# Will this change to a Trainium2 kernel pass its check?

The kernel runs 3 model parts in a row (pe, gru, lumina) on the 8 cores of one Trainium2 chip. It is written with Tile and Bass and kept as a source tree under src/, which a build step joins into one file. The check builds it, runs it in the instruction-level simulator with the race detector on, and compares the outputs with a reference. The source before the change passes.

## The change

~~~diff
--- a/src/common/banks.py
+++ b/src/common/banks.py
@@ -23,13 +23,14 @@
     ("state", (5, 6), "down", "gru", ()),
     ("warm_gru", (7,), "gru", "gru", ()),
     ("shift", (7, 3), "gru", "gru", ("gate_z", "warm_gru")),
-    ("late", (1, 3), "gru", "gru_out", ("gate_rx", "gate_z", "shift")),
+    ("angles", (1,), "gru", "gru", ("gate_rx",)),
+    ("late", (1, 3), "gru", "gru_out", ("gate_rx", "gate_z", "shift", "angles")),
     ("norm_x", (0, 2), "gru_out", "l_in", ()),
     ("rows1_late", (5,), "gru_out", "l_in", ()),
-    ("angles", (7,), "l_in", "l_in", ()),
+    ("early", (3,), "l_in", "l_in", ()),
+    ("rows1_early", (4,), "l_in", "l_in", ()),
     ("pack", (0, 1, 2), "l_qkv", "l_qkv", ()),
     ("mean", (3, 4, 5), "l_qkv", "l_qkv", ()),
-    ("rows1_early", (3, 4), "l_qkv", "l_qkv", ("mean",)),
     ("l_v", (6, 7), "l_qkv", "l_qkv", ()),
     ("l_score", (0, 1, 2), "l_att", "l_att", ()),
     ("l_max", (3, 4, 5), "l_att", "l_att", ()),
--- a/src/common/rope.py
+++ b/src/common/rope.py
@@ -3,6 +3,8 @@
     def __init__(self, wide, bank):
         self.wide, self.bank, self.turned, self.copied = wide, bank, 0, 0
     def add(self, k, jobs):
+        self.spread(k, jobs)()
+    def spread(self, k, jobs):
         nc, sb = k.nc, k.sb
         k.pool.after(k.pe, self.turned)
         for i, (angles, _) in enumerate(jobs):
@@ -10,6 +12,9 @@
             for h in range(2):
                 src = angles.unsqueeze(3).broadcast_to([P, n, 32, 2])
                 spread = k.pool.mark(nc.gpsimd.tensor_copy(self.wide[:, 4 * i : 4 * i + n, h], src))
+        return lambda: self.turn(k, jobs, spread)
+    def turn(self, k, jobs, spread):
+        nc, sb = k.nc, k.sb
         k.pe.after(k.pool, spread)
         k.pe.after(k.act, self.copied)
         ps = sb.bank_bf(self.bank)
@@ -22,6 +27,7 @@
         for i, (angles, out) in enumerate(jobs):
             cols = ps[:, 4 * i * P : (4 * i + angles.shape[1]) * P]
             self.copied = k.act.mark(nc.scalar.copy(out, cols.rearrange("p (t c b) -> p t c b", c=8, b=16)))
+        return self.copied
 class Turn:
     turned = sin = done = None
 def rotate(k, raw, raw_mark, n, cos, sin, bank, bank_free, t1, t2, outs):
--- a/src/gru/layer.py
+++ b/src/gru/layer.py
@@ -2,9 +2,9 @@
 from src.common.lines import Batch
 from src.common.warm import warm
 from src.gru import load, output, state, steps
-def prefetch(k):
+def prefetch(k, between):
     up = k.up_done
-    for items, mark in ((load.input_weights(k), up[0]), (load.recurrent_weights(k), up[3]), (load.output_weights(k), up[5])):
+    for items, mark in ((load.input_weights(k), up[0]), (load.recurrent_weights(k), up[3]), (between, up[7]), (load.output_weights(k), up[7])):
         for key, out, in_ in items:
             k.stream.push(key, out, in_, [(k.pe, mark)])
 def small_loads(k, free):
@@ -20,21 +20,21 @@
         if c == 0:
             state.first(self.k, self.g, self.small, self.blank)
         self.last = mark
-def run(k, entry, start, fold):
+def run(k, entry, start, fold, angles):
     g, late = entry.g, output.Output(k, 2, 1, banks.of("late"))
     def seed():
         k.pe.after(k.act, fold.rows)
         warm(k, banks.of("warm_gru"), 2)
         late.seed()
-    fills = {s: fold.scale for s in range(1, 5)} | {5: fold.keep_shift}
-    steps.run(k, g, entry.last, {0: start, 4: fold.shift, 5: seed}, fills)
+    def beside(parts):
+        return lambda: [part() for part in parts]
+    fills = {s: fold.scale for s in range(5)} | {5: fold.keep_shift}
+    steps.run(k, g, entry.last, {0: start, 4: beside((angles, fold.shift)), 5: seed}, fills)
     tables.use(k, tables.ATTENTION)
     return g, late
-def early_rows(k, g):
-    sb, (bank, bank_rows) = k.sb, banks.of("rows1_early")
-    early = output.Output(k, 0, 2, (bank,))
-    early.seed()
-    k.act.after(k.pe, early.add(g, 0))
-    mark = k.act.mark(k.nc.scalar.copy(sb.g_yT[:, :, :], early.banks[0]))
-    return k.act, output.rows(k, sb.g_yT[:, :, :], (k.act, mark), bank_rows, sb.g_y1[:, 0], k.act)
+def early(k, g):
+    part = output.Output(k, 0, 2, (banks.of("early"),))
+    part.seed()
+    k.act.after(k.pe, part.add(g, 0))
+    return k.act, k.act.mark(k.nc.scalar.copy(k.sb.g_yT[:, :, :], part.banks[0]))
 
--- a/src/gru/steps.py
+++ b/src/gru/steps.py
@@ -70,11 +70,11 @@
         zh, new = gates(k, g, s, products(k, g, s), fills.get(s, lambda: None))
         if s % 2 == 0 and s + 2 < STEPS:
             pieces = pair_pieces(k, s // 2 + 1)
+        if s in calls:
+            calls[s]()
         ahead, behind = FILL[s % 2]
         for call in pieces[:ahead]:
             call()
-        if s in calls:
-            calls[s]()
         state.turn(k, g, s + 1, zh, new, lambda: state.old(k, sb.g_zh[:, :]))
         for call in pieces[ahead : ahead + behind]:
             call()
--- a/src/lumina/enter.py
+++ b/src/lumina/enter.py
@@ -4,7 +4,7 @@
 from src.lumina import load
 from src.lumina.config import EPS, GRU_WIDTH, OWN, XC
 BANK_ANGLES, BANKS_NORM = banks.of("angles"), banks.of("norm_x")
-def norm_and_send(k, g, late):
+def norm_and_send(k, g, late, idle):
     nc, sb = k.nc, k.sb
     parts, n = [], OWN
     for i in range(2):
@@ -15,6 +15,7 @@
     row = lambda ap: ap.unsqueeze(1).broadcast_to([P, XC, n])
     k.dve.after(k.pe, norm.sums(k, parts, BANKS_NORM[0], n))
     k.dve.after(k.dve, x)
+    idle()
     mean = row(sb.bank(BANKS_NORM[0])[:, 0:n])
     centred = k.dve.mark(nc.vector.scalar_tensor_tensor(out=sb.l_cx[:, :, :], in0=mean, scalar=-1.0 / GRU_WIDTH, in1=sb.l_xT[:, :, :], op0=ALU.mult, op1=ALU.add))
     k.act.after(k.dve, centred)
@@ -23,23 +24,24 @@
     root = norm.root(k, BANKS_NORM[1], n, total, GRU_WIDTH, consts.eps(k, EPS), sb.l_rx[:, 1], sb.l_rx[:, 0])
     k.dve.after(k.act, root)
     k.dve.after(k.dve, centred)
-    k.pool.after(k.dve, k.dve.mark(nc.vector.tensor_mul(sb.l_nT[:, :, :], sb.l_cx[:, :, :], row(sb.l_rx[:, 0]))))
+    normed = k.dve.mark(nc.vector.tensor_mul(sb.l_nT[:, :, :], sb.l_cx[:, :, :], row(sb.l_rx[:, 0])))
+    k.pool.after(k.dve, normed)
     k.x.gather("nall", sb.l_nall[:, :, :, :].rearrange("p r c t -> p r (c t)"), sb.l_nT[:, :, :].rearrange("p c t -> p (c t)"), (k.pool, "mod"))
-    return x
+    return x, ((k.act, root), (k.dve, normed))
 def load_angles(k):
     batch = Batch(k.tc, "l_angles")
-    k.pool.after(k.pe, k.down_done)
     load.angles(k, batch)
     return batch
-def tables(k, batch):
+def spread_angles(k, batch):
     sb = k.sb
     batch.done(k.pool)
+    k.pool.after(k.pe, k.down_done)
     angles = rope.Tables(sb.l_angx, BANK_ANGLES)
-    angles.add(k, [(sb.l_angn[:, i], out[:, :].rearrange("p (c s b) -> p s c b", s=2, b=16)) for i, out in enumerate((sb.l_cosT, sb.l_sinT))])
-    return angles.copied
+    return angles.spread(k, [(sb.l_angn[:, i], out[:, :].rearrange("p (c s b) -> p s c b", s=2, b=16)) for i, out in enumerate((sb.l_cosT, sb.l_sinT))])
 def blank(k):
     nc, sb = k.nc, k.sb
     k.pool.after(k.pe, k.down_done)
+    k.pool.after(k.pool, k.pool.n)
     nc.gpsimd.memset(sb.l_qa[64:128, :, :], 0.0)
     k.pool.chain(nc.gpsimd.memset(sb.l_ka[64:128, :, :], 1.0))
     return k.pool.mark(nc.gpsimd.memset(sb.l_va[:, :, :, :], 1.0))
--- a/src/lumina/fold.py
+++ b/src/lumina/fold.py
@@ -5,7 +5,7 @@
 PARTS = ((0, 384), (384, 192))
 class Fold:
     def __init__(self, k):
-        self.k, self.scaled, self.folded, self.rows = k, [], [], 0
+        self.k, self.scaled, self.folded, self.rows = k, [], {}, 0
         sb = k.sb
         self.first = (sb.l_f0, sb.l_f1, sb.l_f2, sb.l_f3, sb.l_f4, sb.l_f5)
     def ready(self, line):
@@ -35,13 +35,14 @@
     def weights(self):
         k, sb = self.k, self.k.sb
         k.dve.after(k.pe, self.shifted)
-        for c in range(XC):
-            k.dve.after(k.act, self.scaled[c])
-            w = sb.l_w_qkv
-            inst = k.nc.vector.scalar_tensor_tensor(
-                out=w[:, c], in0=w[:, c + XC], scalar=sb.l_g1[:, c + XC : c + XC + 1], in1=self.first[c][:, :], op0=ALU.mult, op1=ALU.add
-            )
-            self.folded.append(k.dve.mark(inst))
+        for part, (at, n) in enumerate(PARTS):
+            for c in range(XC):
+                k.dve.after(k.act, self.scaled[c])
+                w = sb.l_w_qkv[:, :, at : at + n]
+                inst = k.nc.vector.scalar_tensor_tensor(
+                    out=w[:, c], in0=w[:, c + XC], scalar=sb.l_g1[:, c + XC : c + XC + 1], in1=self.first[c][:, at : at + n], op0=ALU.mult, op1=ALU.add
+                )
+                self.folded[part, c] = k.dve.mark(inst)
     def seed(self, out, at, n, turned):
         k, sb = self.k, self.k.sb
         k.pe.after(k.act, self.rows)
--- a/src/lumina/layer.py
+++ b/src/lumina/layer.py
@@ -1,6 +1,6 @@
-from src.lumina import attention, enter, load, output, project
+from src.lumina import attention, enter, load, output
 def prefetch_early(k):
-    for key, out, in_ in load.projection_weights(k):
+    for key, out, in_ in load.output_weights(k):
         k.stream.push(key, out, in_, [(k.pe, k.up_done[7])])
 def prefetch_late(k):
     for key, pieces in load.mlp_weights(k):
@@ -8,10 +8,10 @@
 class Angles:
     def __init__(self, k):
         self.batch, self.mark = enter.load_angles(k), None
-    def make(self, k):
-        self.mark = enter.tables(k, self.batch)
-def project_heads(k, fold, angles, ones):
-    return project.run(k, fold, angles, ones)
+    def spread(self, k):
+        self.turn = enter.spread_angles(k, self.batch)
+    def make(self):
+        self.mark = self.turn()
 def weigh_heads(k, turns, v):
     output.partials(k, attention.run(k, turns, v))
 def middle(k, x):
--- a/src/lumina/load.py
+++ b/src/lumina/load.py
@@ -4,10 +4,10 @@
     ins, sb = k.ins, k.sb
     q, key, v = rows(k, "lumina_w_q"), rows(k, "lumina_w_k"), rows(k, "lumina_w_v")
     parts = ((0, q[:, :, 0:128]), (128, key[:, :, 0:128]), (256, q[:, :, 128:192]), (320, key[:, :, 128:192]), (384, v))
-    loads = [(f"l_qkv{i}", sb.l_w_qkv[:, :, at : at + src.shape[2]], src) for i, (at, src) in enumerate(parts)]
-    loads.append(("l_w_o0", sb.l_w_o[:, 0], ins["lumina_w_o"][0:128, :]))
-    loads.append(("l_w_o1", sb.l_w_o[0:64, 1], ins["lumina_w_o"][128:192, :]))
-    return loads
+    return [(f"l_qkv{i}", sb.l_w_qkv[:, :, at : at + src.shape[2]], src) for i, (at, src) in enumerate(parts)]
+def output_weights(k):
+    w, sb = k.ins["lumina_w_o"], k.sb
+    return [("l_w_o0", sb.l_w_o[:, 0], w[0:128, :]), ("l_w_o1", sb.l_w_o[0:64, 1], w[128:192, :])]
 def mod_weights(k):
     sb, src = k.sb, rows(k, "lumina_w_mod")
     parts = ((sb.l_w_mod1, 768, 256), (sb.l_w_mod0, 0, 640), (sb.l_w_mod2, 640, 128), (sb.l_w_mod3, 1024, 128))
--- a/src/lumina/plan.py
+++ b/src/lumina/plan.py
@@ -35,7 +35,7 @@
     ("l_f5", W0 + 19968, (P, 576), F32, "gru", "l_in"),
     ("l_xT", L1, (P, 6, 32), BF, "l_in", "l_wo"),
     ("l_angx", W0 + 84480, (P, 8, 2, 32, 2), BF, "gru", "l_in"),
-    ("l_angn", W0 + 86528, (P, 2, 2, 32), BF, "gru", "l_in"),
+    ("l_angn", L0 + 7424, (P, 2, 2, 32), BF, "up", "l_in"),
     ("l_cosT", W0 + 86784, (P, 256), BF, "gru", "l_qkv"),
     ("l_sinT", W0 + 87296, (P, 256), BF, "gru", "l_qkv"),
     ("l_recv", V0, (P, 8, 384), BF, "l_in", "l_down"),
--- a/src/lumina/project.py
+++ b/src/lumina/project.py
@@ -9,16 +9,16 @@
         ("lumina_gk", [(low, sb.l_ka[0:64, 0]), (high, sb.l_ka[0:64, 1])]),
         ("lumina_gqk", [(low, sb.l_qa[0:64, 2]), (high, sb.l_ka[0:64, 2])]),
     )
-def seed(k, fold):
-    for i in range(3):
+def seed(k, fold, tiles):
+    for i in range(3) if 0 in tiles else ():
         fold.seed(k.sb.bank(BANKS[i])[:, 0:TOKENS], i * P, P, True)
-    for t in range(2):
+    for t in tiles:
         fold.seed(k.sb.bank(BANKS_V[t])[:, 0:192], 384, 192, False)
 def product(k, i, fold):
     nc, sb = k.nc, k.sb
     ps = sb.bank(BANKS[i])[:, 0:TOKENS]
     for c in range(XC):
-        k.pe.after(k.dve, fold.folded[c])
+        k.pe.after(k.dve, fold.folded[0, c])
         inst = nc.tensor.matmul(ps, lhsT=sb.l_w_qkv[:, c, i * P : (i + 1) * P], rhs=sb.l_nall[:, :, c], start=False, stop=(c == XC - 1), skip_group_check=True)
     raw = k.pe.mark(inst)
     k.act.after(k.pe, raw)
@@ -32,10 +32,11 @@
     k.dve.after(k.pe, raw)
     k.dve.after(k.act, m)
     return k.dve.mark(nc.vector.scalar_tensor_tensor(out=sb.l_qg[:, i], in0=sb.bank(BANKS[i])[:, 0:TOKENS], scalar=vectors.col(k, gain), in1=sb.l_rs[:, i], op0=ALU.mult, op1=ALU.mult))
-def values(k, t):
+def values(k, fold, t):
     nc, sb = k.nc, k.sb
     ps = sb.bank(BANKS_V[t])[:, 0:192]
     for c in range(XC):
+        k.pe.after(k.dve, fold.folded[1, c])
         for i in range(4):
             rows = ps[32 * i : 32 * i + 32]
             inst = nc.tensor.matmul(rows, lhsT=sb.l_nall[:, 4 * t + i, c], rhs=sb.l_w_qkv[:, c, 384:576], start=False, stop=(c == XC - 1), skip_group_check=True)
@@ -48,8 +49,6 @@
     sb = k.sb
     raws, squares, turns = {}, {}, {}
     plan = packs(sb)
-    k.pe.after(k.act, tables)
-    seed(k, fold)
     k.x.arrived(k.pe, "nall")
     raws[0], squares[0] = product(k, 0, fold)
     raws[1], squares[1] = product(k, 1, fold)
@@ -57,11 +56,11 @@
     raws[2], squares[2] = product(k, 2, fold)
     normed[1] = head_norm(k, 1, raws[1], squares[1], plan[1][0])
     k.act.after(k.pool, ones)
-    values(k, 0)
+    values(k, fold, 0)
     normed[2] = head_norm(k, 2, raws[2], squares[2], plan[2][0])
     for i in range(3):
         if i == 1:
-            v = values(k, 1)
+            v = values(k, fold, 1)
         k.dve.after(k.act, tables)
         turns[i] = rope.rotate(k, sb.l_qg[:, i], (k.dve, normed[i]), TOKENS, sb.l_cosT[:, :], sb.l_sinT[:, :], BANKS[i], (k.dve, normed[i]), sb.l_t1[:, i], sb.l_t2[:, i], plan[i][1])
     return turns, v
--- a/src/pe/layer.py
+++ b/src/pe/layer.py
@@ -58,9 +58,10 @@
     tables.use(k, tables.GATES)
     for line in (k.act, k.dve):
         k.x.departed(line, k.x.sent)
-    gru_layer.prefetch(k)
+    gru_layer.prefetch(k, lumina_load.projection_weights(k))
     lumina_layer.prefetch_early(k)
     k.gains = mod.gains(k)
     entry = gru_layer.Entry(k, gru_layer.small_loads(k, [(k.pe, k.wo_done)]))
-    return mlp.down(k, act, x2_mark, entry.chunk), entry
+    angles = lumina_layer.Angles(k)
+    return mlp.down(k, act, x2_mark, entry.chunk), entry, angles
 
--- a/src/pe/mlp.py
+++ b/src/pe/mlp.py
@@ -46,16 +46,20 @@
         follow(m, y[m])
     k.down_done = k.pe.n
     return y
-def rows(k, y):
-    nc, sb = k.nc, k.sb
-    a, b = sb.bank_bf(BANKS_ROWS[0]), sb.bank_bf(BANKS_ROWS[1])[0:32]
-    for m in range(KC):
-        k.pe.after(k.dve, y[m])
-        nc.tensor.transpose(a[:, m * P : (m + 1) * P], sb.pe_y0[:, m, 0:P], sb.k_ident[:, :])
-        inst = nc.tensor.transpose(b[:, m * P : (m + 1) * P], sb.pe_y0[:, m, P:OWN], sb.k_ident[:, :])
-    turned = k.pe.mark(inst)
-    k.act.after(k.pe, turned)
-    k.dve.after(k.pe, turned)
-    wide = k.act.mark(nc.scalar.copy(sb.pe_y0n[:, 0], a))
-    return wide, k.dve.mark(nc.vector.tensor_copy(sb.pe_y0n[0:32, 1], b))
+class RowsOf:
+    def __init__(self, k, y):
+        self.k, self.y = k, y
+        self.a, self.b = k.sb.bank_bf(BANKS_ROWS[0]), k.sb.bank_bf(BANKS_ROWS[1])[0:32]
+    def turn(self, chunks):
+        k, sb = self.k, self.k.sb
+        for m in chunks:
+            k.pe.after(k.dve, self.y[m])
+            k.nc.tensor.transpose(self.a[:, m * P : (m + 1) * P], sb.pe_y0[:, m, 0:P], sb.k_ident[:, :])
+            inst = k.nc.tensor.transpose(self.b[:, m * P : (m + 1) * P], sb.pe_y0[:, m, P:OWN], sb.k_ident[:, :])
+        self.turned = k.pe.mark(inst)
+    def copy(self):
+        k, sb = self.k, self.k.sb
+        k.act.after(k.pe, self.turned)
+        wide = k.act.mark(k.nc.scalar.copy(sb.pe_y0n[:, 0], self.a))
+        return wide, k.act.mark(k.nc.scalar.copy(sb.pe_y0n[0:32, 1], self.b))
 
--- a/src/schedule.py
+++ b/src/schedule.py
@@ -5,7 +5,7 @@
 from src.common.warm import warm
 from src.gru import layer as gru
 from src.gru.output import rows as rows_of
-from src.lumina import enter, fold, plan
+from src.lumina import enter, fold, plan, project
 from src.lumina import layer as lumina
 from src.lumina import mlp as mlp_of_lumina
 from src.pe import layer as pe
@@ -17,23 +17,29 @@
     sb = k.sb
     y0, y1, y2 = Rows(k, "y0", 160, 1024), Rows(k, "y1", 96, 768), Rows(k, "y2", 32, 1536)
     with passage(k, "trunk", plan.trunk_use(sb.rows), (), (y0, y1)):
-        y, entry = pe.run(k)
-        angles, ones, folded = lumina.Angles(k), enter.blank(k), fold.Fold(k)
-        g, late = gru.run(k, entry, lambda: lumina.prefetch_late(k), folded)
-        x = enter.norm_and_send(k, g, late)
-        folded.scale()
+        y, entry, angles = pe.run(k)
+        angles.spread(k)
+        ones, folded, y0_rows = enter.blank(k), fold.Fold(k), mlp.RowsOf(k, y)
+        g, late = gru.run(k, entry, lambda: lumina.prefetch_late(k), folded, angles.make)
+        x, free = enter.norm_and_send(k, g, late, lambda: y0_rows.turn(range(4)))
         folded.scale()
         folded.weights()
         last = rows_of(k, sb.l_xT[:, :, :], (k.dve, x), banks.of("rows1_late"), sb.g_y1[:, 1], k.act)
-        wide, narrow = mlp.rows(k, y)
-        k.pe.after(k.dve, narrow)
-        angles.make(k)
+        y0_rows.turn(range(4, 8))
+        wide, narrow = y0_rows.copy()
+        for line, mark in free:
+            k.pe.after(line, mark)
+        project.seed(k, folded, (0,))
+        mark = gru.early(k, g)
+        k.pe.after(k.act, narrow)
+        project.seed(k, folded, (1,))
+        early = rows_of(k, sb.g_yT[:, :, :], mark, banks.of("rows1_early"), sb.g_y1[:, 0], k.act)
         k.x.arrived(k.pool, "nall")
         y0.send(k, 0, 128, sb.pe_y0n[:, 0], (k.act, wide))
-        y0.send(k, 128, 32, sb.pe_y0n[0:32, 1], (k.dve, narrow))
-        turns, v = lumina.project_heads(k, folded, angles.mark, ones)
+        y0.send(k, 128, 32, sb.pe_y0n[0:32, 1], (k.act, narrow))
         y1.send(k, 64, 32, sb.g_y1[0:32, 1], (k.act, last))
-        y1.send(k, 0, 64, sb.g_y1[0:64, 0], gru.early_rows(k, g))
+        y1.send(k, 0, 64, sb.g_y1[0:64, 0], (k.act, early))
+        turns, v = project.run(k, folded, angles.mark, ones)
     with passage(k, "heads", plan.HEADS_USE):
         lumina.weigh_heads(k, turns, v)
     with passage(k, "middle", plan.MIDDLE_USE, (y0, y1)):
~~~

## Review

The diff moves the angle load into the up phase, moves banks, reorders weight streams, and splits the folding. This read of src/common/banks.py asks how banks are assigned to stages and which checks the bank table makes.

~~~text
$ cat -n src/common/banks.py | sed -n '1,60p'
1	from src.common.stages import STAGES
2	ROWS = (
3	    ("tile", (0, 1), "start", "qkv", ()),
4	    ("q", (2,), "start", "qkv", ()),
5	    ("k", (3,), "start", "qkv", ()),
6	    ("pair", (4, 5), "start", "qkv", ()),
7	    ("v", (6,), "start", "qkv", ()),
8	    ("spare", (7,), "start", "qkv", ()),
9	    ("max", (0, 1, 2, 3), "qkv", "att", ("tile", "q", "k")),
10	    ("score", (4, 5), "att", "att", ()),
11	    ("out", (6, 7), "att", "att", ()),
12	    ("own", (2, 3), "wo", "wo", ()),
13	    ("wo", (0, 1, 2, 3), "wo", "wo", ("own",)),
14	    ("norm", (4, 5), "wo", "wo", ()),
15	    ("mod", (7,), "wo", "up", ()),
16	    ("warm_wo", (6,), "wo", "wo", ()),
17	    ("up", (0, 1, 2, 3, 6, 7, 4, 5), "up", "up", ("mod",)),
18	    ("down", (0, 1, 2, 3), "down", "down", ()),
19	    ("rows0", (4, 7), "gru_out", "gru_out", ()),
20	    ("gate_rx", (0, 1), "gru", "gru", ()),
21	    ("gate_z", (2, 3), "gru", "gru", ()),
22	    ("gate_h", (4,), "gru", "gru", ()),
23	    ("state", (5, 6), "down", "gru", ()),
24	    ("warm_gru", (7,), "gru", "gru", ()),
25	    ("shift", (7, 3), "gru", "gru", ("gate_z", "warm_gru")),
26	    ("late", (1, 3), "gru", "gru_out", ("gate_rx", "gate_z", "shift")),
27	    ("norm_x", (0, 2), "gru_out", "l_in", ()),
28	    ("rows1_late", (5,), "gru_out", "l_in", ()),
29	    ("angles", (7,), "l_in", "l_in", ()),
30	    ("pack", (0, 1, 2), "l_qkv", "l_qkv", ()),
31	    ("mean", (3, 4, 5), "l_qkv", "l_qkv", ()),
32	    ("rows1_early", (3, 4), "l_qkv", "l_qkv", ("mean",)),
33	    ("l_v", (6, 7), "l_qkv", "l_qkv", ()),
34	    ("l_score", (0, 1, 2), "l_att", "l_att", ()),
35	    ("l_max", (3, 4, 5), "l_att", "l_att", ()),
36	    ("l_out", (3, 4, 5), "l_att", "l_att", ("l_max",)),
37	    ("l_row", (6, 7), "l_att", "l_att", ()),
38	    ("warm_att", (7,), "l_att", "l_att", ("l_row",)),
39	    ("part", (0, 1, 2, 6), "l_wo", "l_wo", ()),
40	    ("sum", (7, 0), "l_wo", "l_wo", ("part",)),
41	    ("l_norm", (3, 4), "l_wo", "l_wo", ()),
42	    ("warm_wo2", (5,), "l_wo", "l_wo", ()),
43	    ("gate", (0, 2), "l_ff", "l_ff", ()),
44	    ("gated", (1, 6), "l_ff", "l_ff", ()),
45	    ("part2", (3, 4, 5, 7), "l_down", "l_down", ()),
46	    ("sum2", (0, 6), "l_down", "l_down", ()),
47	    ("rows2", (1, 2), "l_down", "l_down", ()),
48	)
49	def checked(rows):
50	    stage, table = STAGES.index, {}
51	    for i, (name, banks, first, last, _) in enumerate(rows):
52	        for other, others, a, b, _ in rows[:i]:
53	            meet = stage(first) <= stage(b) and stage(a) <= stage(last) and set(banks) & set(others)
54	            assert not meet or other in rows[i][4], (other, name)
55	        table[name] = banks
56	    return table
57	TABLE = checked(ROWS)
58	def of(name):
59	    banks = TABLE[name]
60	    return banks[0] if len(banks) == 1 else banks
~~~

src/lumina/plan.py is the file of the Lumina memory plan. This read asks where l_angn, l_angx, l_w_qkv and the other tiles lie and over which stages they live.

~~~text
$ cat -n src/lumina/plan.py | sed -n '1,77p'
1	from src.common.names import BF, F32, P
2	from src.pe.plan import A0, W_DN
3	W0 = 68608
4	V0 = 4096
5	L0, L1 = A0, A0 + 29184 + 18048
6	ROWS = (
7	    ("l_w_qkv", W0, (P, 12, 576), BF, "down", "l_qkv"),
8	    ("l_w_o", W0 + 13824, (P, 2, 1536), BF, "down", "l_wo"),
9	    ("l_w_mod0", A0 + 29184, (P, 12, 640), BF, "wo", "wo"),
10	    ("l_w_mod3", A0 + 44544, (P, 12, 128), BF, "wo", "wo"),
11	    ("l_w_mod1", 4096, (P, 12, 256), BF, "att", "wo"),
12	    ("l_w_mod2", A0 + 20736, (P, 12, 128), BF, "wo", "wo"),
13	    ("l_w_gate", W0 + 47616, (P, 12, 512), BF, "gru", "l_ff"),
14	    ("l_w_up", W0 + 59904, (P, 12, 512), BF, "gru", "l_ff"),
15	    ("l_w_down", W0 + 72192, (P, 4, 1536), BF, "gru", "l_down"),
16	    ("l_silu", 3264, (P, 12), BF, "start", "wo"),
17	    ("l_modown", 3296, (P, 9), F32, "start", "gru"),
18	    ("l_mod", 3360, (P, 8, 9), F32, "start", "end"),
19	    ("l_g1", 3648, (P, 12), F32, "start", "end"),
20	    ("l_g2", 3712, (P, 12), F32, "start", "end"),
21	    ("l_th", 3776, (P, 12), F32, "start", "gru"),
22	    ("l_c0", 3872, (P, 12), F32, "start", "gru"),
23	    ("l_nT", L0 + 1536, (P, 6, 32), BF, "l_in", "l_in"),
24	    ("l_cx", L0 + 1920, (P, 6, 32), F32, "l_in", "l_in"),
25	    ("l_sqx", L0 + 2688, (P, 6, 32), BF, "l_in", "l_in"),
26	    ("l_rx", L0 + 3072, (P, 2, 32), F32, "l_in", "l_in"),
27	    ("l_nall", L0 + 7680, (P, 8, 6, 32), BF, "up", "l_qkv"),
28	    ("l_sh", 3936, (P, 12), BF, "start", "end"),
29	    ("l_brow", W0 + 22272, (P, 576), BF, "gru", "l_qkv"),
30	    ("l_f0", L0 + 5120, (P, 576), F32, "gru", "l_in"),
31	    ("l_f1", L0 + 10752, (P, 576), F32, "gru", "l_in"),
32	    ("l_f2", L0 + 13056, (P, 576), F32, "gru", "l_in"),
33	    ("l_f3", L0 + 15360, (P, 576), F32, "gru", "l_in"),
34	    ("l_f4", L0 + 52480, (P, 576), F32, "gru", "l_in"),
35	    ("l_f5", W0 + 19968, (P, 576), F32, "gru", "l_in"),
36	    ("l_xT", L1, (P, 6, 32), BF, "l_in", "l_wo"),
37	    ("l_angx", W0 + 84480, (P, 8, 2, 32, 2), BF, "gru", "l_in"),
38	    ("l_angn", W0 + 86528, (P, 2, 2, 32), BF, "gru", "l_in"),
39	    ("l_cosT", W0 + 86784, (P, 256), BF, "gru", "l_qkv"),
40	    ("l_sinT", W0 + 87296, (P, 256), BF, "gru", "l_qkv"),
41	    ("l_recv", V0, (P, 8, 384), BF, "l_in", "l_down"),
42	    ("l_h2all", V0 + 6144, (P, 8, 12, 32), BF, "l_in", "l_ff"),
43	    ("l_sq", V0 + 18432, (P, 3, 256), BF, "l_qkv", "l_qkv"),
44	    ("l_rs", V0 + 19968, (P, 3, 256), F32, "l_qkv", "l_qkv"),
45	    ("l_ln", V0 + 23040, (P, 3, 256), F32, "l_qkv", "l_qkv"),
46	    ("l_qg", V0 + 26112, (P, 3, 256), BF, "l_qkv", "l_qkv"),
47	    ("l_t1", V0 + 27648, (P, 3, 256), BF, "l_qkv", "l_qkv"),
48	    ("l_t2", V0 + 29184, (P, 3, 256), BF, "l_qkv", "l_qkv"),
49	    ("l_qa", W_DN + 19456, (P, 3, 256), BF, "gru", "l_att"),
50	    ("l_ka", W_DN + 20992, (P, 3, 256), BF, "gru", "l_att"),
51	    ("l_va", W_DN + 22528, (P, 2, 3, 128), BF, "gru", "l_att"),
52	    ("l_PT", V0 + 35328, (P, 3, 2, 256), BF, "l_att", "l_att"),
53	    ("l_lnr", V0 + 38400, (P, 2, 256), F32, "l_att", "l_att"),
54	    ("l_rl", V0 + 40448, (P, 2, 256), F32, "l_att", "l_att"),
55	    ("l_m2", V0 + 42496, (P, 6), BF, "l_att", "l_att"),
56	    ("l_mix", V0 + 42528, (P, 2, 256), BF, "l_att", "l_wo"),
57	    ("l_send", V0 + 43552, (P, 8, 12, 32), BF, "l_wo", "l_down"),
58	    ("l_x2", V0 + 18432, (P, 12, 32), F32, "l_wo", "l_down"),
59	    ("l_x2b", V0 + 19968, (P, 12, 32), BF, "l_wo", "l_wo"),
60	    ("l_c", V0 + 20736, (P, 12, 32), F32, "l_wo", "l_wo"),
61	    ("l_sq2", V0 + 22272, (P, 12, 32), BF, "l_wo", "l_wo"),
62	    ("l_rstd", V0 + 23040, (P, 2, 32), F32, "l_wo", "l_wo"),
63	    ("l_h2", V0 + 23296, (P, 12, 32), BF, "l_wo", "l_wo"),
64	    ("l_hid", V0 + 24064, (P, 4, 256), BF, "l_ff", "l_down"),
65	    ("l_sg", V0 + 26112, (P, 2, 256), F32, "l_ff", "l_ff"),
66	    ("l_c2", V0 + 28160, (P, 12, 32), F32, "l_down", "l_down"),
67	    ("l_y", V0 + 29696, (P, 12, 32), BF, "l_down", "end"),
68	    ("l_yn", V0 + 30464, (32, 1536), BF, "l_down", "end"),
69	)
70	AFTER_TRUNK = ("l_recv", "l_h2all", "l_PT", "l_lnr", "l_rl", "l_m2", "l_mix", "l_send", "l_x2", "l_x2b", "l_c", "l_sq2", "l_rstd", "l_h2", "l_hid", "l_sg", "l_c2", "l_y", "l_yn")
71	def trunk_use(rows):
72	    return [row[0] for row in rows if row[0] not in AFTER_TRUNK]
73	HEADS_USE = ("k_mats", "k_minus", "l_qa", "l_ka", "l_va", "l_m2", "l_PT", "l_lnr", "l_rl", "l_mix", "l_w_o", "l_send", "l_recv")
74	MIDDLE_USE = ("k_mats", "k_eps", "l_mod", "l_g2", "l_recv", "l_x2", "l_xT", "l_x2b", "l_c", "l_sq2", "l_rstd", "l_h2", "l_h2all")
75	TAIL_USE = (
76	    "k_mats", "l_mod", "l_recv", "l_x2", "l_h2all", "l_w_gate", "l_w_up", "l_w_down", "l_sg", "l_hid", "l_send", "l_c2", "l_y", "l_yn",
77	)
~~~

The plan moves l_angn to L0+7424 from stage up, where l_nall starts at L0+7680. This read asks where the trunk issues the prefetches, the angle load and the down product.

~~~text
$ cat -n src/pe/layer.py | sed -n '1,65p'
1	from src.common import banks, consts, tables, vectors
2	from src.common.lines import Batch
3	from src.common.warm import warm
4	from src.gru import layer as gru_layer
5	from src.lumina import layer as lumina_layer
6	from src.lumina import load as lumina_load
7	from src.lumina import mod
8	from src.pe import attention, first, load, mlp, output, project
9	from src.pe.config import TILES
10	class Loads:
11	    def __init__(self, k):
12	        tc = k.tc
13	        self.early, self.late, self.consts, self.qkv = (Batch(tc, n) for n in ("early", "late", "consts", "qkv"))
14	        self.angles, self.own = Batch(tc, "angles"), Batch(tc, "own")
15	        self.x = [Batch(tc, f"x{t}") for t in range(TILES)]
16	def start(k):
17	    loads = Loads(k)
18	    load.x_tiles(k, loads.x)
19	    consts.load(k, loads.consts)
20	    load.projection_weights(k, loads.qkv)
21	    vectors.load_early(k, loads.early)
22	    load.angles(k, loads.angles)
23	    vectors.load_late(k, loads.late)
24	    return loads
25	def run(k):
26	    nc, sb = k.nc, k.sb
27	    loads = start(k)
28	    loads.x[TILES - 1].done(k.sp)
29	    for key, out, in_ in (*load.output_weights(k), *load.up_weights(k), *load.down_weights(k)[:4]):
30	        k.stream.push(key, out, in_)
31	    projected, s = first.run(k, loads)
32	    k.pe.after(k.act, projected.angles)
33	    k.cols = vectors.turn(k, loads.late, project.BANK_SPARE)
34	    silu = mod.condition(k, (k.pool, k.cols))
35	    attention.run(k, projected, s)
36	    k.sp.after(k.dve, projected.turns[2, 0].done)
37	    load.own_rows(k, loads.own)
38	    for key, out, in_ in (*load.down_weights(k)[4:], *lumina_load.mod_weights(k)[:1]):
39	        k.stream.push(key, out, in_)
40	    warm(k, attention.BANKS_SCORE[1], 12)
41	    mod_loads = lumina_load.mod_weights(k)
42	    k.x.arrived(k.sp, "mix2")
43	    for (key, out, in_), free in zip(mod_loads[1:3], ((k.pe, s.weighed[2, 1, 9]), (k.dve, s.divided[2, 1]))):
44	        k.stream.push(key, out, in_, [free])
45	    x_mark = output.own_transposed(k, loads.own, (s.max_ring.read[s.max_ring.count - 1],) * 2)
46	    k.stream.push(*mod_loads[3], [(k.dve, x_mark)])
47	    def idle(i):
48	        if i == 0:
49	            k.pe.after(k.dve, s.divided[2, 1])
50	            mod.columns(k, silu, (6, 7))
51	            warm(k, banks.of("warm_wo"), 4)
52	        else:
53	            k.mod = mod.columns(k, silu, (0, 1, 2, 3, 4, 5, 8))
54	            warm(k, banks.of("warm_wo"), 4)
55	    h2 = output.run(k, x_mark, s, idle)
56	    tables.use(k, tables.GELU)
57	    act, x2_mark = mlp.up(k, h2, (mod.BANK, mod.send(k, k.mod, h2)))
58	    tables.use(k, tables.GATES)
59	    for line in (k.act, k.dve):
60	        k.x.departed(line, k.x.sent)
61	    gru_layer.prefetch(k)
62	    lumina_layer.prefetch_early(k)
63	    k.gains = mod.gains(k)
64	    entry = gru_layer.Entry(k, gru_layer.small_loads(k, [(k.pe, k.wo_done)]))
65	    return mlp.down(k, act, x2_mark, entry.chunk), entry
~~~

The diff rewrites src/gru/steps.py so that the calls run before the pieces. This read asks which readers and writers use banks 1, 3 and 7 around steps 4 and 5.

~~~text
$ cat -n src/gru/steps.py | sed -n '1,80p'
1	from src.common import banks
2	from src.common.names import ACT
3	from src.gru import state
4	from src.gru.config import EACH, FIRST_BLOCK, GROUPS, KC, SEQ, STEPS
5	BANKS_RX, BANKS_Z, BANK_H = banks.of("gate_rx"), banks.of("gate_z"), banks.of("gate_h")
6	GATES = {"r": slice(0, 1), "z": slice(1, 2), "n": slice(2, 3), "r n": slice(0, 3, 2)}
7	FILL = ((5, 1), (7, 1))
8	class Steps:
9	    def __init__(self):
10	        self.heads, self.tails, self.state, self.read, self.added = {}, {}, {}, {}, {}
11	def by_gate(k, lhs, rows, gates, out, start, stop):
12	    cols = GATES[gates]
13	    n = EACH * len(range(3)[cols])
14	    gate = rows.rearrange("p (g n) -> p g n", g=3)
15	    for j in range(GROUPS):
16	        rhs = gate[:, cols, EACH * j : EACH * (j + 1)]
17	        inst = k.nc.tensor.matmul(out[32 * j : 32 * j + 32, 0:n], lhsT=lhs, rhs=rhs, start=start, stop=stop, skip_group_check=True)
18	    return inst
19	def input_pieces(k, pair, gates, out):
20	    sb, x0 = k.sb, SEQ * (FIRST_BLOCK + 2 * pair)
21	    calls = [lambda c=c: by_gate(k, sb.pe_y0[:, c, x0 : x0 + 2 * SEQ], sb.g_w_in[:, c], gates, out, c == 0, False) for c in range(KC)]
22	    return [*calls, lambda: by_gate(k, sb.k_ones[0:1, 0:32], sb.g_b_in[:, :], gates, out, False, True)]
23	def pair_pieces(k, pair):
24	    rx, z = input_pieces(k, pair, "r n", k.sb.bank(BANKS_RX[pair % 2])), input_pieces(k, pair, "z", k.sb.bank(BANKS_Z[pair % 2]))
25	    return [*rx, z[0], z[-1], *z[1:-1]]
26	def of_state(k, g, s, gate, out, start):
27	    for c in range(KC):
28	        k.pe.after(k.act if c < 4 else k.dve, (g.heads if c < 4 else g.tails)[s])
29	        inst = by_gate(k, k.sb.g_hT[:, c, s], k.sb.g_w_back[:, c], gate, out, start and c == 0, c == KC - 1)
30	    return k.pe.mark(inst)
31	def products(k, g, s):
32	    sb, pair = k.sb, s // 2
33	    rx, z, h = sb.bank(BANKS_RX[pair % 2]), sb.bank(BANKS_Z[pair % 2]), sb.bank(BANK_H)
34	    pieces = pair_pieces(k, 0) if s == 0 else []
35	    for call in pieces[: KC + 1]:
36	        call()
37	    for i in range(8):
38	        k.stream.wait(k.pe, f"g_w_back{i}")
39	    marks = [of_state(k, g, s, "r", rx, False), of_state(k, g, s, "n", h, s % 2 == 0)]
40	    for call in pieces[KC + 1 :]:
41	        call()
42	    return [*marks, of_state(k, g, s, "z", z, False)]
43	def gates(k, g, s, marks, fill):
44	    nc, sb = k.nc, k.sb
45	    rx, z, h = sb.bank(BANKS_RX[s // 2 % 2]), sb.bank(BANKS_Z[s // 2 % 2]), sb.bank(BANK_H)
46	    k.act.after(k.pe, marks[0])
47	    sig_r = k.act.mark(nc.scalar.activation(out=sb.g_r[:, :], in_=rx[:, 0:EACH], func=ACT.Sigmoid))
48	    k.dve.after(k.act, sig_r)
49	    k.dve.after(k.pe, marks[1])
50	    k.dve.chain(nc.vector.tensor_mul(sb.g_t[:, :], sb.g_r[:, :], h[:, 0:EACH]))
51	    g.added[s] = k.dve.mark(nc.vector.tensor_add(sb.g_t[:, :], sb.g_t[:, :], rx[:, EACH : 2 * EACH]))
52	    fill()
53	    k.act.after(k.pe, marks[2])
54	    k.act.after(k.dve, g.read.get(s - 1))
55	    sig_z = k.act.mark(nc.scalar.activation(out=sb.g_z[:, :], in_=z[:, 0:EACH], func=ACT.Sigmoid))
56	    k.act.after(k.dve, g.added[s])
57	    tanh = k.act.mark(nc.scalar.activation(out=sb.g_n[:, :], in_=sb.g_t[:, :], func=ACT.Tanh))
58	    k.dve.after(k.act, sig_z)
59	    k.dve.after(k.dve, g.state[s - 1])
60	    zh = k.dve.mark(state.old(k, sb.g_zhb[:, :]))
61	    k.dve.after(k.act, tanh)
62	    return zh, k.dve.mark(state.minus_new(k, sb.g_nub[:, :]))
63	def run(k, g, y_last, calls, fills):
64	    sb = k.sb
65	    for i in range(2):
66	        k.stream.wait(k.pe, f"g_w_in{i}")
67	    k.pe.after(k.dve, y_last)
68	    pieces = []
69	    for s in range(STEPS):
70	        zh, new = gates(k, g, s, products(k, g, s), fills.get(s, lambda: None))
71	        if s % 2 == 0 and s + 2 < STEPS:
72	            pieces = pair_pieces(k, s // 2 + 1)
73	        ahead, behind = FILL[s % 2]
74	        for call in pieces[:ahead]:
75	            call()
76	        if s in calls:
77	            calls[s]()
78	        state.turn(k, g, s + 1, zh, new, lambda: state.old(k, sb.g_zh[:, :]))
79	        for call in pieces[ahead : ahead + behind]:
80	            call()
~~~

The diff splits the folding into two parts with a dictionary of marks. This read asks what scale, shift, keep_shift, seed and weights wait for, and how many scale calls are needed.

~~~text
$ cat -n src/lumina/fold.py | sed -n '1,50p'
1	from src.common import banks
2	from src.common.names import ACT, ALU, P
3	from src.lumina.config import KC, SHIFT_A, XC
4	BANKS_SHIFT = banks.of("shift")
5	PARTS = ((0, 384), (384, 192))
6	class Fold:
7	    def __init__(self, k):
8	        self.k, self.scaled, self.folded, self.rows = k, [], [], 0
9	        sb = k.sb
10	        self.first = (sb.l_f0, sb.l_f1, sb.l_f2, sb.l_f3, sb.l_f4, sb.l_f5)
11	    def ready(self, line):
12	        for i in range(5):
13	            self.k.stream.wait(line, f"l_qkv{i}")
14	        line.after(self.k.dve, self.k.gains)
15	    def scale(self):
16	        k, c = self.k, len(self.scaled)
17	        self.ready(k.act)
18	        inst = k.nc.scalar.activation(out=self.first[c][:, :], in_=k.sb.l_w_qkv[:, c], func=ACT.Copy, scale=k.sb.l_g1[:, c : c + 1])
19	        self.scaled.append(k.act.mark(inst))
20	    def shift(self):
21	        k, sb = self.k, self.k.sb
22	        self.ready(k.pe)
23	        for c in range(KC):
24	            j = c % 4
25	            lhs = sb.l_sh[:, c : c + 1].broadcast_to([P, 32])
26	            for bank, (at, n) in zip(BANKS_SHIFT, PARTS):
27	                out = sb.bank(bank)[32 * j : 32 * j + 32, 0:n]
28	                inst = k.nc.tensor.matmul(out, lhsT=lhs, rhs=sb.l_w_qkv[:, c, at : at + n], start=c < 4, stop=c >= KC - 4, skip_group_check=True)
29	        self.shifted = k.pe.mark(inst)
30	    def keep_shift(self):
31	        k = self.k
32	        k.act.after(k.pe, self.shifted)
33	        for bank, (at, n) in zip(BANKS_SHIFT, PARTS):
34	            self.rows = k.act.mark(k.nc.scalar.copy(k.sb.l_brow[:, at : at + n], k.sb.bank(bank)[:, 0:n]))
35	    def weights(self):
36	        k, sb = self.k, self.k.sb
37	        k.dve.after(k.pe, self.shifted)
38	        for c in range(XC):
39	            k.dve.after(k.act, self.scaled[c])
40	            w = sb.l_w_qkv
41	            inst = k.nc.vector.scalar_tensor_tensor(
42	                out=w[:, c], in0=w[:, c + XC], scalar=sb.l_g1[:, c + XC : c + XC + 1], in1=self.first[c][:, :], op0=ALU.mult, op1=ALU.add
43	            )
44	            self.folded.append(k.dve.mark(inst))
45	    def seed(self, out, at, n, turned):
46	        k, sb = self.k, self.k.sb
47	        k.pe.after(k.act, self.rows)
48	        rows, by = sb.l_brow[:, at : at + n], sb.k_32th[:, :].broadcast_to([P, out.shape[1] if turned else P])
49	        lhs, rhs = (rows, by) if turned else (by, rows)
50	        k.nc.tensor.matmul(out, lhsT=lhs, rhs=rhs, start=True, stop=False, skip_group_check=True)
~~~

The moved tile l_angn lies relative to L0, which is A0, imported by src/lumina/plan.py from src/pe/plan.py. This read asks who else lies at these bytes and over which stages.

~~~text
$ cat -n src/pe/plan.py | sed -n '1,45p'
1	from src.common.names import BF, F32, P
2	W_QKV, W_O, W_UP, W_DN, A0 = 4096, 10240, 26624, 92160, 157696
3	X_TILES = W_DN + 45056
4	DN_HEAD = 16
5	ROWS = (
6	    ("w_qkv", W_QKV, (P, 3, 8, P), BF, "start", "qkv"),
7	    ("w_o", W_O, (P, 8, 1024), BF, "start", "wo"),
8	    ("w_up", W_UP, (P, 8, 8, 512), BF, "start", "up"),
9	    ("w_dn", W_DN, (P, DN_HEAD, 1024), BF, "start", "down"),
10	    ("w_dn_tail", W_DN + DN_HEAD * 2048, (P, 32 - DN_HEAD, 1024), BF, "att", "down"),
11	    ("pe_x", X_TILES, (P, 10, 1024), BF, "start", "qkv"),
12	    ("pe_hT", A0, (P, 8, 1280), BF, "start", "qkv"),
13	    ("pe_hn", W_DN + 32768, (P, 4, 1024), BF, "start", "qkv"),
14	    ("pe_qb", A0 + 24576, (P, 2, 512), BF, "start", "qkv"),
15	    ("pe_t1", A0 + 26624, (P, 2, 512), BF, "start", "qkv"),
16	    ("pe_t2", W_DN + 40960, (P, 2, 512), BF, "start", "qkv"),
17	    ("pe_cvb", A0 + 28672, (P, P), F32, "start", "qkv"),
18	    ("pe_qa", A0 + 29184, (P, 2, 1280), BF, "start", "att"),
19	    ("pe_ka", A0 + 34304, (P, 2, 1280), BF, "start", "att"),
20	    ("pe_va", A0 + 39424, (P, 10, 256), BF, "start", "att"),
21	    ("pe_cosT", A0 + 44544, (P, 1280), BF, "start", "qkv"),
22	    ("pe_sinT", A0 + 47104, (P, 1280), BF, "start", "qkv"),
23	    ("pe_mixall", A0 + 49664, (P, 8, 160), BF, "start", "wo"),
24	    ("v_bqkv", A0 + 53504, (1, 3, P), BF, "start", "qkv"),
25	    ("pe_angn", A0 + 52224, (P, 2, 10, 32), BF, "start", "qkv"),
26	    ("pe_angx", W_DN + 43008, (P, 8, 2, 32, 2), BF, "start", "qkv"),
27	    ("pe_PT0", A0, (P, 10, 512), BF, "att", "att"),
28	    ("pe_PT1", A0 + 10240, (P, 10, 512), BF, "att", "att"),
29	    ("pe_m2", A0 + 20480, (P, 2, 4, 2), F32, "att", "att"),
30	    ("pe_m1", A0 + 20608, (P, 2, 4), BF, "att", "att"),
31	    ("pe_ln", A0 + 20672, (P, 512), F32, "att", "att"),
32	    ("pe_rl", A0 + 22720, (P, 512), F32, "att", "att"),
33	    ("pe_mix", A0 + 24768, (P, 8, 160), BF, "att", "wo"),
34	    ("pe_xo", A0 + 44544, (P, 2, 1024), BF, "att", "att"),
35	    ("pe_xT", A0 + 52224, (P, 8, 160), BF, "att", "wo"),
36	    ("pe_x2", A0, (P, 8, 160), F32, "wo", "down"),
37	    ("pe_x2b", A0 + 5120, (P, 8, 160), BF, "wo", "wo"),
38	    ("pe_c", A0 + 7680, (P, 8, 160), F32, "wo", "wo"),
39	    ("pe_sq", A0 + 12800, (P, 8, 160), BF, "wo", "wo"),
40	    ("pe_h2", A0 + 15360, (P, 8, 160), BF, "wo", "up"),
41	    ("pe_rstd", A0 + 17920, (P, 2, 160), F32, "wo", "wo"),
42	    ("pe_hid", A0 + 29184, (P, 32, 160), BF, "up", "down"),
43	    ("pe_y0", A0 + 19200, (P, 8, 160), BF, "down", "l_in"),
44	    ("pe_y0n", A0 + 21760, (P, 2, 1024), BF, "down", "l_qkv"),
45	)
~~~

The plan showed pe_x2b at A0+5120 to A0+7680 in stage wo. Hazards now named: l_angn at A0+7424 over the bytes of pe_x2b; bank 1 for angles during the GRU; banks 4 and 7 with rows0; the queue of the angle load. This read of src/pe/output.py asks who writes and reads pe_x2b, and where wo_done is set.

~~~text
$ cat -n src/pe/output.py | sed -n '1,48p'
1	from src.common import banks, consts, norm, vectors
2	from src.common.names import ALU, P
3	from src.pe.config import EPS, KC, OWN, WIDTH
4	BANKS, BANKS_OWN, BANKS_NORM = banks.of("wo"), banks.of("own"), banks.of("norm")
5	def own_transposed(k, batch, free):
6	    nc, sb = k.nc, k.sb
7	    batch.done(k.pe)
8	    for half in range(2):
9	        ps = sb.bank_bf(BANKS_OWN[half])[:, 0 : 4 * OWN].rearrange("p (k t) -> p k t", k=4)
10	        k.pe.after(*free[half])
11	        for i in range(4):
12	            c = 4 * half + i
13	            nc.tensor.transpose(ps[:, i, 0:P], sb.pe_xo[:, 0, c * P : (c + 1) * P], sb.k_ident[:, :])
14	            inst = nc.tensor.transpose(ps[:, i, P:OWN], sb.pe_xo[0:32, 1, c * P : (c + 1) * P], sb.k_ident[0:32, 0:32])
15	        k.dve.after(k.pe, k.pe.mark(inst))
16	        mark = k.dve.mark(nc.vector.tensor_copy(sb.pe_xT[:, 4 * half : 4 * half + 4], ps))
17	    return mark
18	def run(k, x_mark, attention, idle):
19	    nc, sb = k.nc, k.sb
20	    bias = sb.v_bols[:, :].unsqueeze(2).broadcast_to([P, KC, OWN])
21	    k.dve.after(k.dve, x_mark)
22	    k.dve.after(k.pool, k.cols)
23	    for h in range(2):
24	        k.dve.after(k.pe, attention.weighed[2, h, 9])
25	    added = k.dve.mark(nc.vector.tensor_tensor(out=sb.pe_x2[:, :, :], in0=sb.pe_xT[:, :, :], in1=bias, op=ALU.add))
26	    for j in range(3):
27	        k.x.arrived(k.pe, f"mix{j}")
28	    for i in range(2):
29	        k.stream.wait(k.pe, f"w_o{i}")
30	    k.pe.after(k.dve, x_mark)
31	    read, parts = {}, []
32	    for m in range(KC):
33	        ps = sb.bank(BANKS[m % 4])[:, 0:OWN]
34	        k.pe.after(k.dve, read.get(m - 4))
35	        for r in range(KC):
36	            inst = nc.tensor.matmul(ps, lhsT=sb.w_o[:, r, m * P : (m + 1) * P], rhs=sb.pe_mixall[:, r], start=(r == 0), stop=(r == KC - 1))
37	        k.dve.after(k.pe, k.pe.mark(inst))
38	        k.dve.after(k.dve, added)
39	        read[m] = k.dve.mark(
40	            nc.vector.scalar_tensor_tensor(out=sb.pe_x2[:, m], in0=ps, scalar=vectors.col(k, "pe_ls_a", m), in1=sb.pe_x2[:, m], op0=ALU.mult, op1=ALU.add)
41	        )
42	        k.act.after(k.dve, read[m])
43	        parts.append((sb.pe_x2b[:, m], k.act, k.act.mark(nc.scalar.copy(sb.pe_x2b[:, m], sb.pe_x2[:, m]))))
44	    k.wo_done = k.pe.n
45	    return norm.feature_norm(
46	        k, sb.pe_x2[:, :, :], read[KC - 1], parts, sb.pe_c[:, :, :], sb.pe_sq[:, :, :], sb.pe_rstd[:, 1], sb.pe_rstd[:, 0], KC, OWN, WIDTH,
47	        consts.eps(k, EPS), BANKS_NORM, sb.pe_h2[:, :, :], lambda i: vectors.col(k, "pe_g_m", i), lambda i: vectors.col(k, "pe_b_m", i), idle,
48	    )
~~~

wo_done is set at src/pe/output.py line 44, before the norm that reads pe_x2b, so that mark alone does not cover the last bytes. This read of src/lumina/mod.py asks whether send makes pool wait for h2.

~~~text
$ cat -n src/lumina/mod.py | sed -n '1,44p'
1	from src.common import banks, vectors
2	from src.common.names import ACT, P
3	from src.lumina.config import GAIN_A, GAIN_M, KC, SHIFT_A
4	BANK = banks.of("mod")
5	def vector(k, which, c=0, count=1):
6	    at = KC * which + c
7	    return k.sb.l_mod[:, :, :].rearrange("p r j -> p (r j)")[:, at : at + count]
8	def condition(k, cols):
9	    nc, sb = k.nc, k.sb
10	    cond = vectors.col(k, "lumina_cond", 0, KC)
11	    k.act.after(*cols)
12	    k.pool.after(*cols)
13	    k.pool.after(k.act, k.act.mark(nc.scalar.activation(out=sb.l_th[:, :], in_=cond, func=ACT.Tanh, scale=0.5)))
14	    k.pool.chain(nc.gpsimd.tensor_mul(sb.l_c0[:, :], sb.l_th[:, :], cond))
15	    k.pool.chain(nc.gpsimd.tensor_add(sb.l_c0[:, :], sb.l_c0[:, :], cond))
16	    return k.pool.mark(nc.gpsimd.tensor_scalar_mul(sb.l_silu[:, :], sb.l_c0[:, :], 0.5))
17	def chunk(k, j, silu):
18	    nc, sb = k.nc, k.sb
19	    w, key, at = {5: (sb.l_w_mod2, "l_mod2", 0), 6: (sb.l_w_mod1, "l_mod0", 0), 7: (sb.l_w_mod1, "l_mod0", 1), 8: (sb.l_w_mod3, "l_mod3", 0)}.get(
20	        j, (sb.l_w_mod0, "l_mod1", j)
21	    )
22	    k.pe.after(k.pool, silu)
23	    k.stream.wait(k.pe, key)
24	    for c in range(KC):
25	        inst = nc.tensor.matmul(sb.bank(BANK)[:, j : j + 1], lhsT=w[:, c, at * P : (at + 1) * P], rhs=sb.l_silu[:, c : c + 1], start=(c == 0), stop=(c == KC - 1))
26	    return inst
27	def columns(k, silu, blocks):
28	    for j in blocks:
29	        inst = chunk(k, j, silu)
30	    return k.pe.mark(inst)
31	def send(k, mark, past):
32	    for line, m in past:
33	        k.pool.after(line, m)
34	    nc, sb = k.nc, k.sb
35	    k.dve.after(k.pe, mark)
36	    k.pool.after(k.dve, read := k.dve.mark(nc.vector.tensor_add(sb.l_modown[:, :], sb.bank(BANK)[:, 0:9], vectors.col(k, "lumina_b_mod", 0, 9))))
37	    k.x.gather("mod", sb.l_mod[:, :, :], sb.l_modown[:, :])
38	    return read
39	def gains(k):
40	    nc, sb = k.nc, k.sb
41	    k.x.arrived(k.dve, "mod")
42	    nc.vector.tensor_copy(sb.l_sh[:, :], vector(k, SHIFT_A, 0, KC))
43	    nc.vector.tensor_scalar_add(sb.l_g1[:, :], vector(k, GAIN_A, 0, KC), 1.0)
44	    return k.dve.mark(nc.vector.tensor_scalar_add(sb.l_g2[:, :], vector(k, GAIN_M, 0, KC), 1.0))
~~~

The readers of pe_x2b sit in the norm after wo_done. This read of src/common/norm.py asks in what order the sums read pe_x2b before h2 is made.

~~~text
$ cat -n src/common/norm.py | sed -n '1,65p'
1	from src.common.names import ACT, ALU, P
2	def affine(k, line, out, x, scale, shift):
3	    if line is k.act:
4	        return line.mark(k.nc.scalar.activation(out=out, in_=x, func=ACT.Identity, scale=scale, bias=shift))
5	    return line.mark(k.nc.vector.tensor_scalar(out=out, in0=x, scalar1=scale, scalar2=shift, op0=ALU.mult, op1=ALU.add))
6	def sums(k, parts, bank, n):
7	    ps = k.sb.bank(bank)[:, 0:n]
8	    for i, (part, line, mark) in enumerate(parts):
9	        k.pe.after(line, mark)
10	        inst = k.nc.tensor.matmul(ps, lhsT=k.sb.k_ones[:, :], rhs=part, start=(i == 0), stop=(i == len(parts) - 1))
11	    return k.pe.mark(inst)
12	def root(k, bank, n, mark, width, eps, ln, rstd):
13	    nc = k.nc
14	    k.act.after(k.pe, mark)
15	    m = k.act.mark(nc.scalar.activation(out=ln, in_=k.sb.bank(bank)[:, 0:n], func=ACT.Ln, scale=1.0 / width, bias=eps))
16	    k.act.after(k.act, m)
17	    m = k.act.mark(nc.scalar.activation(out=rstd, in_=ln, func=ACT.Exp, scale=-0.5))
18	    return m
19	def feature_norm(k, x, x_mark, parts, c, sq, ln, rstd, chunks, n, width, eps, banks, out, gain, bias, idle=None):
20	    nc, sb = k.nc, k.sb
21	    total = sums(k, parts, banks[0], n)
22	    mean = sb.bank(banks[0])[:, 0:n].unsqueeze(1).broadcast_to([P, chunks, n])
23	    k.dve.after(k.pe, total)
24	    k.dve.after(k.dve, x_mark)
25	    half, squares, centred = chunks // 2, [], {}
26	    for a, b in ((0, half), (half, chunks)):
27	        centred[a] = k.dve.mark(
28	            nc.vector.scalar_tensor_tensor(out=c[:, a:b], in0=mean[:, a:b], scalar=-1.0 / width, in1=x[:, a:b], op0=ALU.mult, op1=ALU.add)
29	        )
30	    if idle:
31	        idle(0)
32	    for a, b in ((0, half), (half, chunks)):
33	        k.act.after(k.dve, centred[a])
34	        m = k.act.mark(nc.scalar.activation(out=sq[:, a:b], in_=c[:, a:b], func=ACT.Square))
35	        squares += [(sq[:, i], k.act, m) for i in range(a, b)]
36	    total = sums(k, squares, banks[1], n)
37	    if idle:
38	        idle(1)
39	    m = root(k, banks[1], n, total, width, eps, ln, rstd)
40	    k.dve.after(k.act, m)
41	    k.dve.after(k.dve, centred[half])
42	    m = k.dve.chain(nc.vector.tensor_mul(c, c, rstd.unsqueeze(1).broadcast_to([P, chunks, n])))
43	    k.act.after(k.dve, m)
44	    marks = [(line, affine(k, line, out[:, i], c[:, i], gain(i), bias(i))) for i, line in ((i, (k.dve, k.act)[i % 2]) for i in range(chunks))]
45	    return marks[-2:]
46	def short_norm(k, x_mark, x, xb, c, sq, ln, rstd, chunks, n, width, eps, banks, out, gain, bias, idle, follow):
47	    nc, sb, half = k.nc, k.sb, chunks // 2
48	    wide = lambda column: column.unsqueeze(2).broadcast_to([P, column.shape[1], n])
49	    row = lambda ap, count=chunks: ap.unsqueeze(1).broadcast_to([P, count, n])
50	    total = sums(k, [(xb[:, i], k.dve, x_mark - 1) for i in range(chunks)], banks[0], n)
51	    idle(0)
52	    k.dve.after(k.pe, total)
53	    k.dve.after(k.dve, x_mark)
54	    centred = k.dve.chain(nc.vector.scalar_tensor_tensor(out=c, in0=row(sb.bank(banks[0])[:, 0:n]), scalar=-1.0 / width, in1=x, op0=ALU.mult, op1=ALU.add))
55	    k.act.after(k.dve, centred)
56	    squared = k.act.mark(nc.scalar.activation(out=sq, in_=c, func=ACT.Square))
57	    total = sums(k, [(sq[:, i], k.act, squared) for i in range(chunks)], banks[1], n)
58	    idle(1)
59	    m = root(k, banks[1], n, total, width, eps, ln, rstd)
60	    k.dve.after(k.act, squared)
61	    k.dve.chain(nc.vector.tensor_mul(c, c, wide(gain)))
62	    k.dve.after(k.act, m)
63	    for i, part in enumerate((slice(0, half), slice(half, chunks))):
64	        k.dve.chain(nc.vector.tensor_mul(c[:, part], c[:, part], row(rstd, half)))
65	        follow(i, k.dve.mark(nc.vector.tensor_add(out[:, part], c[:, part], wide(bias[:, part]))))
~~~

This read of src/gru/state.py asks how turn uses banks 5 and 6 around the moved calls.

~~~text
$ cat -n src/gru/state.py | sed -n '1,49p'
1	from src.common import banks
2	from src.common.names import ALU, P
3	from src.gru.config import EACH, GROUPS, SEQ
4	BANK_A, BANK_B = banks.of("state")
5	SWAP = [(i + 16) % 32 for i in range(32)]
6	def columns(matrix, parity, groups=slice(0, GROUPS)):
7	    return matrix.rearrange("p (j two b) -> p j two b", j=GROUPS, two=2)[:, groups, parity]
8	def turn_part(k, part, matrix, parity, first, last):
9	    nc, rhs = k.nc, columns(matrix, parity)
10	    flags = dict(start=first, stop=last, skip_group_check=True)
11	    a, b = (k.sb.bank(bank)[:, 0 : GROUPS * SEQ] for bank in (BANK_A, BANK_B))
12	    head = k.pe.mark(nc.tensor.matmul(a, lhsT=part[:, 0:P], rhs=rhs, **flags))
13	    return head, k.pe.mark(nc.tensor.matmul(b, lhsT=part[:, EACH - P : EACH], rhs=rhs, **flags))
14	def keep_turned(k, g, s, marks):
15	    nc, sb = k.nc, k.sb
16	    at = SEQ * (s % 2)
17	    dst = sb.g_hT[:, :, s, at : at + SEQ]
18	    a, b = (sb.bank(bank)[:, 0 : GROUPS * SEQ].rearrange("p (j b) -> p j b", b=SEQ) for bank in (BANK_A, BANK_B))
19	    k.act.after(k.pe, marks[0])
20	    g.heads[s] = k.act.mark(nc.scalar.copy(dst[:, 0:4], a))
21	    k.dve.after(k.pe, marks[1])
22	    nc.vector.tensor_copy(dst[0:64, 4:6], b[64:128, 0:GROUPS:2])
23	    g.tails[s] = k.dve.mark(nc.vector.tensor_copy(dst[64:128, 4:6], b[64:128, 1:GROUPS:2]))
24	def first(k, g, small, blank):
25	    small.done(k.dve)
26	    small.done(k.pe)
27	    g.state[-1] = k.dve.mark(k.nc.vector.tensor_copy(k.sb.g_h[:, :], k.sb.g_hb[:, :]))
28	    k.act.after(k.pool, blank)
29	    k.dve.after(k.pool, blank)
30	    keep_turned(k, g, 0, turn_part(k, k.sb.g_hb, k.sb.k_ident, 0, True, True))
31	def blank(k):
32	    return k.pool.chain(k.nc.gpsimd.memset(k.sb.g_hT[:, :, :, :], 0.0))
33	def turn(k, g, s, zh, new, between):
34	    sb, parity = k.sb, (s - 1) % 2
35	    k.pe.after(k.dve, zh)
36	    turn_part(k, sb.g_zhb, sb.k_ident, parity, True, False)
37	    k.pe.after(k.dve, new)
38	    marks = turn_part(k, sb.g_nub, sb.k_minus[:, :], parity, False, True)
39	    between()
40	    keep_turned(k, g, s, marks)
41	def old(k, out):
42	    return k.nc.vector.tensor_mul(out, k.sb.g_z[:, :], k.sb.g_h[:, :])
43	def minus_new(k, out):
44	    return k.nc.vector.scalar_tensor_tensor(out=out, in0=k.sb.g_z[:, :], scalar=1.0, in1=k.sb.g_n[:, :], op0=ALU.subtract, op1=ALU.mult)
45	def keep(k, g, s):
46	    nc, sb = k.nc, k.sb
47	    g.read[s] = k.dve.chain(minus_new(k, sb.g_nu[:, :]))
48	    k.dve.chain(nc.vector.tensor_sub(sb.g_hs[:, :], sb.g_zh[:, :], sb.g_nu[:, :]))
49	    g.state[s] = k.dve.mark(nc.vector.stream_shuffle(sb.g_h[:, :], sb.g_hs[:, :], SWAP))
~~~

This read of src/lumina/load.py asks for the queue of the angle load.

~~~text
$ cat -n src/lumina/load.py | sed -n '1,25p'
1	def rows(k, name):
2	    return k.ins[name][:, :].rearrange("(k p) n -> p k n", p=128)
3	def projection_weights(k):
4	    ins, sb = k.ins, k.sb
5	    q, key, v = rows(k, "lumina_w_q"), rows(k, "lumina_w_k"), rows(k, "lumina_w_v")
6	    parts = ((0, q[:, :, 0:128]), (128, key[:, :, 0:128]), (256, q[:, :, 128:192]), (320, key[:, :, 128:192]), (384, v))
7	    loads = [(f"l_qkv{i}", sb.l_w_qkv[:, :, at : at + src.shape[2]], src) for i, (at, src) in enumerate(parts)]
8	    loads.append(("l_w_o0", sb.l_w_o[:, 0], ins["lumina_w_o"][0:128, :]))
9	    loads.append(("l_w_o1", sb.l_w_o[0:64, 1], ins["lumina_w_o"][128:192, :]))
10	    return loads
11	def mod_weights(k):
12	    sb, src = k.sb, rows(k, "lumina_w_mod")
13	    parts = ((sb.l_w_mod1, 768, 256), (sb.l_w_mod0, 0, 640), (sb.l_w_mod2, 640, 128), (sb.l_w_mod3, 1024, 128))
14	    return [(f"l_mod{i}", dst[:, :, :], src[:, :, at : at + n]) for i, (dst, at, n) in enumerate(parts)]
15	def mlp_weights(k):
16	    sb, out = k.sb, []
17	    for key, dst, name in (("l_gate", sb.l_w_gate, "lumina_w_gate"), ("l_up", sb.l_w_up, "lumina_w_up")):
18	        src = rows(k, name)
19	        out.append((key, [(dst[:, c], src[:, c]) for c in range(src.shape[1])]))
20	    src = rows(k, "lumina_w_down")
21	    out.append(("l_down", [(sb.l_w_down[:, c, at : at + 512], src[:, c, at : at + 512]) for c in range(src.shape[1]) for at in range(0, 1536, 512)]))
22	    return out
23	def angles(k, batch):
24	    for i, name in enumerate(("lumina_cos", "lumina_sin")):
25	        batch.load(k.nc.gpsimd, k.sb.l_angn[:, i], k.ins[name][:, :].rearrange("(t p) d -> p t d", p=128))
~~~

src/lumina/mod.py lines 32 to 33 make pool wait on h2 before the angle load on gpsimd. No hazard examined was left firing; whether the bank and wait orders traced are complete is what the run answers.

## Verdict

1. The change loads l_angn before down, turns angles at step 4, interleaves rows0 with the norm, splits folding, and reorders streams.
2. l_angn (A0+7424 to A0+7680) covers the end of pe_x2b; wo_done (src/pe/output.py line 44) precedes its reads. src/lumina/mod.py lines 32-33 make pool wait for h2, which follows those sums (src/common/norm.py lines 21-45). l_f0 ends at 5120+2304=7424 and l_nall starts at 7680.
3. l_angx lies in w_dn_tail; spread still waits for down_done.
4. Bank 1: the readers of step 3 precede zh, which PE awaits in turn (src/gru/state.py line 35). late.seed awaits fold.rows, a later act mark than the table copies.
5. Banks 4 and 7: gate_h and shift are read before the late product; the narrow mark covers both row copies before V seed 1 and rows1_early.
6. Banks 0 and 2: root and normed cover the norm readers.
7. Scale count: steps 0-4 plus one equals the former four plus two.
8. Streams: l_qkv waits for up[7], g_w_o for a later mark than before; step-0 scale waits on earlier pushes and on the dve mark gains.
9. Weightiest risk was the lost wait on pe_x2b; it is covered. Open but light: library refusals, since lib/ was not read.

Forecast: passes.

## The check

~~~text
tile_stack_pe_gru_lumina.py: 47 modules, 1953 lines
Relative error of output 0 in the simulator: 2.944e-03
Relative error of output 1 in the simulator: 4.073e-03
Relative error of output 2 in the simulator: 4.553e-03
1 passed
~~~

## What the pass rests on

The changed kernel passed with errors of 2.944e-03 to 4.553e-03. The narrow wait in src/schedule.py orders the y0 copy before the second V seed reuses bank 7. Does the check notice when just that wait is taken away?

The wait of PE on the act mark narrow guards bank 7. RowsOf.copy has act read partitions 0 to 31 of that bank as BANKS_ROWS[1], while project.seed for tile 1 has PE start a new V product in BANKS_V[1], the same bank, columns 0 to 191. Between the last transposes and that seed, the diff has PE wait for root and normed, neither of which follows the copy. Without the wait, the seed and the copy are unordered, which the race detector should report.

~~~diff
--- a/src/schedule.py
+++ b/src/schedule.py
@@ -31,7 +31,6 @@
             k.pe.after(line, mark)
         project.seed(k, folded, (0,))
         mark = gru.early(k, g)
-        k.pe.after(k.act, narrow)
         project.seed(k, folded, (1,))
         early = rows_of(k, sb.g_yT[:, :, :], mark, banks.of("rows1_early"), sb.g_y1[:, 0], k.act)
         k.x.arrived(k.pool, "nall")
~~~

Data race: the race detector likely reports a RaceCondition on PSUM between the PE seed matmul into bank 7 and the act copy that reads the y0 rows there.

~~~text
tile_stack_pe_gru_lumina.py: 47 modules, 1952 lines
E   concourse.bass_interp.WorkerRaceCondition: Worker process crashed during simulation: 1 (exit code 1), 2 (exit code 1), 3 (exit code 1), 4 (exit code 1), 5 (exit code 1), 6 (exit code 1), 7 (exit code 1), 8 (exit code 1)
E   Worker 1 raised bass_rust.PsumBankConflict: PSUM bank conflict (core 0): PE WRITE(psum_banks) and the earlier Activation READ(psum_banks) both use PSUM bank 7, partitions 0-31, and nothing orders them: the earlier instruction is Activation instruction #186 and engine PE is only synchronized with Activation instructions through #182. Two engines may not access one 2048-byte PSUM bank within the same 32-partition quadrant at the same time, reads included and whether or not their bytes overlap (here partitions 0-31 on Activation and 0-127 on PE): the bank is one single-ported RAM per partition and the hardware does not arbitrate. On trn2 the NEFF runs to completion and NRT reports TRAINIUM_NC_ERROR_TYPE_PSUM_COLLISION (NRT_EXEC_COMPLETED_WITH_ERR, code 1004), a colliding read can return corrupted data and a colliding Activation or DVE write is mostly dropped; measured for every pairing of a PE write, an Activation read or write and a DVE read or write in one block, clean across quadrants and across banks. Order the two with a semaphore wait, or put them on different banks. (neuron-c
E   Prior Instruction I-3591 : ACT TensorCopy out=[dt.bfloat16@timed_kernel/pe_y0n_155_set+1024:[[2048, 32], [1, 1024]]] in=[dt.bfloat16@psum_banks_set+7168:[[8192, 32], [1, 1024]]]  update:S[line_act]++1 layer=timed_kernel
E   Current Instruction I-3684 :  PE Matmult out=[dt.float32@psum_banks_set+3584:[[4096, 128], [1, 192]]] in=[dt.bfloat16@timed_kernel/l_brow_197_set+384:[[576, 128], [1, 192]], dt.bfloat16@timed_kernel/k_32th_105_set:[[1, 128], [0, 128]]] start_tensor_calc=True stop_tensor_calc=False tile_size=(128, 128) tile_position=(0, 0)  layer=timed_kernel
E   Prior READ AP: PhysicalAccessPattern(ap=[[8192, 32], [1, 1024]], offset=7168, dtype=dt.bfloat16, dynamic_ap_info=None, memref='psum_banks', memsetref='psum_banks_set', shape_register=None, bass_ap=None)
E   Current WRITE AP: PhysicalAccessPattern(ap=[[4096, 128], [1, 192]], offset=3584, dtype=dt.float32, dynamic_ap_info=None, memref='psum_banks', memsetref='psum_banks_set', shape_register=None, bass_ap=None)
E   Prior Instruction Traceback:
E     File "test_sim_stack_pe_gru_lumina.py", line 1161, in test_tile_stack_pe_gru_lumina
E       _rtest()
E     File "test_sim_stack_pe_gru_lumina.py", line 867, in test_tile_stack_pe_gru_lumina
E       _ret = tile_stack_pe_gru_lumina_kernel(tc, ins, outs)
E     File "src/main.py:36, in tile_stack_pe_gru_lumina_kernel
E       schedule__run(k)
E     File "src/schedule.py:15, in schedule__run
E       schedule__stages(k)
E     File "src/schedule.py:29, in schedule__stages
E       wide, narrow = y0_rows.copy()
E     File "src/pe/mlp.py:64, in copy
E       return wide, k.act.mark(k.nc.scalar.copy(sb.pe_y0n[0:32, 1], self.b))
E   Current Instruction Traceback:
E     File "test_sim_stack_pe_gru_lumina.py", line 1161, in test_tile_stack_pe_gru_lumina
E       _rtest()
E     File "test_sim_stack_pe_gru_lumina.py", line 867, in test_tile_stack_pe_gru_lumina
E       _ret = tile_stack_pe_gru_lumina_kernel(tc, ins, outs)
E     File "src/main.py:36, in tile_stack_pe_gru_lumina_kernel
E       schedule__run(k)
E     File "src/schedule.py:15, in schedule__run
E       schedule__stages(k)
E     File "src/schedule.py:34, in schedule__stages
E       lumina_project__seed(k, folded, (1,))
E     File "src/lumina/project.py:16, in lumina_project__seed
E       fold.seed(k.sb.bank(lumina_project__BANKS_V[t])[:, 0:192], 384, 192, False)
E     File "src/lumina/fold.py:51, in seed
E       k.nc.tensor.matmul(out, lhsT=lhs, rhs=rhs, start=True, stop=False, skip_group_check=True)
E   (The other workers' errors are in this exception's `raised`, and on stderr.)
1 failed
~~~

## Why

In src/schedule.py of the changed version, PE waits for the act mark narrow, counted on the semaphore line_act, before project.seed for tile 1 writes bank 7. RowsOf.copy in src/pe/mlp.py has act read the last 32 y0 rows from that bank. With only this wait removed, the run failed: worker 1 raised PsumBankConflict, because act instruction #186 read bank 7 while PE was synchronized with act only through #182. The runs do not isolate the other orders, such as the pool wait on h2 before l_angn is loaded over the end of pe_x2b.

To carry away: the source before the change and the changed version passed with PE waiting for the narrow y0 copy before PE wrote bank 7 again, and the changed version without that wait failed.

Read before the verdict: src/common/banks.py:1-60, src/lumina/plan.py:1-77, src/pe/layer.py:1-65, src/gru/steps.py:1-80, src/lumina/fold.py:1-50, src/pe/plan.py:1-45, src/pe/output.py:1-48, src/lumina/mod.py:1-44, src/common/norm.py:1-65, src/gru/state.py:1-49, src/lumina/load.py:1-25.
